# Will this change to a Trainium2 kernel pass its check?

The kernel runs 3 model parts in a row (beit, qwen317, starcoder3) on the 8 cores of one Trainium2 chip. It is written with Tile and Bass and kept as a source tree under src/, which a build step joins into one file. The check builds it, runs it in the instruction-level simulator with the race detector on, and compares the outputs with a reference. The source before the change passes.

## The change

~~~diff
--- a/src/beit/attn.py
+++ b/src/beit/attn.py
@@ -1,6 +1,6 @@
 from src.beit import load
 from src.beit.config import ORDER, TILES
-from src.common import exchange, stream
+from src.common import clock, exchange, stream
 from src.common.kit import ACT, FREE, MAX
 UNITS = 2 * TILES
 SEMS = ("a_s", "a_max", "a_exp", "a_rec", "a_pt", "a_pd", "a_pa", "a_av", "a_mix", "a_sent")
@@ -9,6 +9,7 @@
     return (s["a_pa"], (u + 1) // 4) if u % 4 == 3 else (s["a_pd"], u + 1 - (u + 1) // 4)
 def pe(k):
     nc, s, p, pT, v = k.nc.tensor, k.sem, k.sb("b_p"), k.sb("b_pT"), k.sb("b_v")
+    clock.spin(k, 3, 6)
     nc.wait_ge(s["l_qe"], 2 * TILES)
     nc.wait_ge(s["l_ve"], TILES)
     stream.landed(k, nc, load.TOEP)
--- a/src/beit/fold.py
+++ b/src/beit/fold.py
@@ -10,14 +10,14 @@
         stream.landed(k, engine, load.WQKV + m)
 def scale_pool(k):
     nc, s = k.nc.gpsimd, k.sem
-    nc.wait_ge(s["c_d"], VECS)
+    nc.wait_ge(s["c_d"], VECS[0])
     ready(k, nc)
     for j in range(FT):
         if j not in ON_ACT:
             nc.tensor_scalar(k.sb("b_wf")[:, j, :], k.sb("b_wqkv")[:, j, :], column(k, "beit_g_a", j), 0.0, MUL, ADD).then_inc(s["w_pool"], 1)
 def scale_act(k):
     nc, s = k.nc.scalar, k.sem
-    nc.wait_ge(s["c_d"], VECS)
+    nc.wait_ge(s["c_d"], VECS[0])
     ready(k, nc)
     for j in ON_ACT:
         nc.activation(k.sb("b_wf")[:, j, :], k.sb("b_wqkv")[:, j, :], ACT.Copy, scale=column(k, "beit_g_a", j)).then_inc(s["w_act"], 1)
@@ -36,7 +36,7 @@
     nc.matmul(k.bank(2)[:, 0:128], k.sb("b_one")[0:1, :], k.sb("b_vrow")[0:1, :], start=True, stop=True).then_inc(s["w_b"], 1)
 def first_dve(k):
     nc, s = k.nc.vector, k.sem
-    nc.wait_ge(s["c_d"], VECS)
+    nc.wait_ge(s["c_d"], VECS[0])
     nc.tensor_copy(k.sb("b_bab")[:], column(k, "beit_b_a", 0, 8)).then_inc(s["w_d"], 1)
     nc.memset(k.sb("b_one")[0:1, :], 1.0)
 def bias_dve(k):
--- a/src/beit/ln1.py
+++ b/src/beit/ln1.py
@@ -1,6 +1,6 @@
 from src.beit import fold, load
 from src.beit.config import FT, TILES
-from src.common import stream
+from src.common import clock, consts, stream
 from src.common.counts import ROOT_LN1, STAT_LN1
 from src.common.kit import ACT, ADD, MUL, SUB
 SEMS = ("l_st", "l_hn", "l_tr", "l_ev", "l_qk", "l_v", "l_qe", "l_ve")
@@ -20,10 +20,16 @@
             nc.reciprocal(rs[:, n : n + 1], rs[:, n : n + 1]).then_inc(s["flip"], 1)
             nc.wait_ge(s["flip"], ROOT_LN1 + n + 1)
             nc.tensor_scalar(h[:, n, :], x[:, n, :], mv[:, n, 0:1], rs[:, n : n + 1], SUB, MUL).then_inc(s["l_hn"], 1)
+        if i == 0:
+            consts.vecs_dve(k, 0)
+            fold.first_dve(k)
         if i == 1:
             fold.bias_dve(k)
         if i == 2:
             fold.value_dve(k)
+        if i == TILES + 3:
+            consts.vecs_dve(k, 1)
+            consts.vecs_dve(k, 2)
         if i >= 4:
             n = i - 4
             nc.wait_ge(s["l_v"], n + 1)
@@ -62,6 +68,12 @@
             t.then_inc(s["l_tr"], 1)
         if i == 0:
             fold.bias_pe(k)
+            clock.spin(k, 7, 4)
+        if i == TILES:
+            nc.wait_ge(s["w_d"], 5)
+            consts.pe(k, 1)
+            consts.pe(k, 2)
+            clock.spin(k, 3, 4)
         if i >= 1:
             n = i - 1
             if n == 0:
--- a/src/beit/load.py
+++ b/src/beit/load.py
@@ -27,7 +27,7 @@
     return k.ins[name][:, :].rearrange("(j p) c -> p j c", p=128)
 def small_dve(k):
     nc, s = k.nc.vector, k.sem["b_pre"]
-    nc.wait_ge(k.sem["c_d"], VECS)
+    nc.wait_ge(k.sem["c_d"], VECS[1])
     nc.tensor_copy(k.sb("b_lsmT")[:], column(k, "beit_ls_m", 0, 8)).then_inc(s, 1)
     nc.tensor_tensor(k.sb("b_bdl")[:], column(k, "beit_b_down", 0, 8), column(k, "beit_ls_m", 0, 8), MUL).then_inc(s, 1)
 
--- a/src/beit/oproj.py
+++ b/src/beit/oproj.py
@@ -29,6 +29,7 @@
             t.then_inc(s["o_p"], 1)
 def residual_pool(k):
     nc, s, xb = k.nc.gpsimd, k.sem["o_xb"], k.sb("b_xb")
+    nc.wait_ge(k.sem["l_ve"], TILES)
     for n in range(7):
         stream.landed(k, nc, load.SMALL + n)
     nc.tensor_tensor(xb[:], k.sb("b_bo")[:], k.sb("b_lsa")[:], MUL).then_inc(s, 1)
--- a/src/beit/plan.py
+++ b/src/beit/plan.py
@@ -6,7 +6,7 @@
                        ("b_wup", (128, 8, 512), BF), ("b_wdown", (128, 4, 1024), BF))
     folded, _ = stack(W1 + 35_328, ("b_wf", (128, 8, 384), BF), ("b_bvb", (128, 128), F32), ("b_vrow", (1, 128), F32), ("b_one", (1, 128), F32), ("b_bab", (128, 8), BF),
                       ("b_kb", (128, 1), F32))
-    packs, _ = stack(ACTS + 40_960, ("vec_rows0", (128, 128), BF), ("vec_rows1", (128, 128), BF))
+    packs, _ = stack(ACTS + 40_960, ("vec_rows0", (128, 128), BF), ("vec_rows1", (128, 128), BF), ("vec_rows2", (128, 128), BF))
     first, _ = stack(ACTS, ("b_x", (128, 5, 1024), BF), ("b_hT", (128, 8, 640), BF))
     attn, end = stack(ACTS + 20_480, ("b_qT", (128, 640), BF), ("b_kT", (128, 640), BF), ("b_v", (128, 5, 128), BF),
                       ("b_p", (128, 2, 640), BF), ("b_pT", (128, 2, 640), BF), ("b_mix", (128, 5, 128), BF))
--- a/src/common/consts.py
+++ b/src/common/consts.py
@@ -1,17 +1,18 @@
 from concourse import mybir
 from src.common.kit import ADD, BF, F32, FREE
 PACKS = (
-    (("beit_g_a", 8), ("beit_b_a", 8), ("beit_b_q", 1), ("beit_b_k", 1), ("beit_g_m", 8), ("beit_b_m", 8), ("beit_b_up", 4),
-     ("beit_b_down", 8), ("beit_ls_m", 8)),
+    (("beit_g_a", 8), ("beit_b_a", 8), ("beit_b_q", 1), ("beit_b_k", 1)),
+    (("beit_g_m", 8), ("beit_b_m", 8), ("beit_b_up", 4), ("beit_b_down", 8), ("beit_ls_m", 8)),
     (("qwen317_g_a", 16), ("qwen317_g_m", 16), ("starcoder3_g_m", 24), ("starcoder3_b_m", 24), ("starcoder3_b_up", 6)),
 )
 WIDTH = tuple(sum(n for _, n in pack) for pack in PACKS)
-SEMS = ("c_pool", "c_d", "c_v0", "c_v1", "c_p")
-VECS = 10
+SEMS = ("c_pool", "c_d", "c_v0", "c_v1", "c_v2", "c_p")
+VECS = (7, 8, 9)
+PLACE = ((7, 0), (2, 0), (2, 64))
 MASKED = -1e30
 def rows():
     return [("ident", (128, 128), BF), ("flip", (128, 128), BF), ("pick", (128, 16), BF), ("spread", (128, 240), BF), ("ident32", (128, 128), F32), ("ones", (128, 128), BF),
-            ("vecs0", (128, WIDTH[0]), F32), ("vecs1", (128, WIDTH[1]), F32),
+            *((f"vecs{p}", (128, w), F32) for p, w in enumerate(WIDTH)),
             ("mask", (128, 128), BF), ("warm", (128, 8), F32), ("ones32", (128, 1), F32), ("twos32", (128, 1), F32), ("eps6", (128, 1), F32), ("eps5", (128, 1), F32)]
 def column(k, name, j, n=1):
     for p, pack in enumerate(PACKS):
@@ -21,44 +22,41 @@
                 return k.sb(f"vecs{p}")[:, at + j : at + j + n]
             at += count
     raise KeyError(name)
-def loads_act(k):
-    for p, pack in enumerate(PACKS):
-        at = 0
-        k.nc.scalar.wait_ge(k.sem["c_pool"], p + 1)
-        for name, n in pack:
-            src = k.ins[name][:].rearrange("(j f) -> j f", f=128)
-            k.nc.scalar.dma_start(out=k.sb(f"vec_rows{p}")[at : at + n, :], in_=src).then_inc(k.sem[f"c_v{p}"], 16)
-            at += n
+def loads(k, engine, p):
+    at = 0
+    for name, n in PACKS[p]:
+        src = k.ins[name][:].rearrange("(j f) -> j f", f=128)
+        engine.dma_start(out=k.sb(f"vec_rows{p}")[at : at + n, :], in_=src).then_inc(k.sem[f"c_v{p}"], 16)
+        at += n
 def pool(k):
     nc, s = k.nc.gpsimd, k.sem["c_pool"]
-    for p in range(2):
-        nc.memset(k.sb(f"vec_rows{p}")[:], 0.0).then_inc(s, 1)
     for name in ("ident", "flip", "mask"):
         nc.memset(k.sb(name)[:], 0.0).then_inc(s, 1)
-    nc.wait_ge(s, 5)
     differ, least = mybir.AluOpType.not_equal, mybir.AluOpType.is_ge
-    for name, step, base, op, fill in (("ident", -1, 0, differ, 1.0), ("flip", 1, -127, differ, 1.0), ("mask", -1, 0, least, MASKED)):
+    for n, (name, step, base, op, fill) in enumerate((("ident", -1, 0, differ, 1.0), ("flip", 1, -127, differ, 1.0), ("mask", -1, 0, least, MASKED))):
         t = k.sb(name)[:]
+        nc.wait_ge(s, n + 1)
         nc.affine_select(out=t, in_=t, pattern=[[step, 128]], compare_op=op, fill=fill, base=base, channel_multiplier=1).then_inc(s, 1)
 def dve(k):
     nc, s = k.nc.vector, k.sem
     for name, value in (("eps6", 1e-6), ("eps5", 1e-5), ("ones", 1.0), ("ones32", 1.0), ("twos32", 2.0), ("spread", 0.0)):
         nc.memset(k.sb(name)[:], value).then_inc(s["c_d"], 1)
+def turned(k, p):
+    return k.bank_bf(PLACE[p][0])[:, PLACE[p][1] : PLACE[p][1] + WIDTH[p]]
+def vecs_dve(k, p):
+    k.nc.vector.wait_ge(k.sem["c_p"], 3 if p else 1)
+    k.nc.vector.tensor_copy(k.sb(f"vecs{p}")[:], turned(k, p)).then_inc(k.sem["c_d"], 1)
 def dve_late(k):
     nc, s, ident = k.nc.vector, k.sem, k.sb("ident")
-    nc.wait_ge(s["c_pool"], 6)
+    nc.wait_ge(s["c_pool"], 4)
     nc.tensor_copy(k.sb("ident32")[:], ident[:]).then_inc(s["c_d"], 1)
     with k.nc.allow_low_precision("sums of zeros and one 1 are exact"):
         nc.tensor_reduce(k.sb("pick")[:], ident[:].rearrange("p (r q) -> p q r", q=16), axis=FREE, op=ADD).then_inc(s["c_d"], 1)
-    nc.wait_ge(s["c_d"], 8)
+    nc.wait_ge(s["c_d"], 11)
     nc.tensor_copy(k.sb("spread")[:, 112:128], k.sb("pick")[:]).then_inc(s["c_d"], 1)
-    for p in range(2):
-        nc.wait_ge(s["c_p"], p + 1)
-        nc.tensor_copy(k.sb(f"vecs{p}")[:], k.bank_bf(6 + p)[:, 0 : WIDTH[p]]).then_inc(s["c_d"], 1)
-def pe(k):
-    nc, s = k.nc.tensor, k.sem
-    nc.wait_ge(s["c_pool"], 6)
-    for p, pack in enumerate(PACKS):
-        nc.wait_ge(s[f"c_v{p}"], 16 * len(pack))
-        nc.transpose(k.bank_bf(6 + p)[:, 0:128], k.sb(f"vec_rows{p}")[:], k.sb("ident")[:]).then_inc(s["c_p"], 1)
+def pe(k, p):
+    nc, s, n = k.nc.tensor, k.sem, WIDTH[p]
+    nc.wait_ge(s["c_pool"], 4)
+    nc.wait_ge(s[f"c_v{p}"], 16 * len(PACKS[p]))
+    nc.transpose(turned(k, p), k.sb(f"vec_rows{p}")[0:n, :], k.sb("ident")[0:n, 0:n]).then_inc(s["c_p"], 1)
 
--- a/src/main.py
+++ b/src/main.py
@@ -17,7 +17,6 @@
 from src.qwen import oproj as q_oproj
 from src.qwen import plan as q_plan
 from src.qwen import qkv as q_qkv
-from src.star import load as s_load
 from src.star import mlp as s_mlp
 from src.star import norm as s_norm
 from src.star import plan as s_plan
@@ -50,9 +49,7 @@
         k.y2_all = nc.dram_tensor("y2_all", [256, 3072], BF)
         k.sem = sems.take(tc, LOCAL, REMOTE)
         with tc.tile_critical(name="layers"):
-            stream.issue(k, b_load.loads(k, pid), 0)
-            q_load.small_sp(k)
-            stream.issue(k, q_load.loads(k) + s_load.loads(k), b_load.END)
+            schedule.sp(k, pid)
             schedule.pe(k)
             schedule.act(k)
             schedule.dve(k)
--- a/src/schedule.py
+++ b/src/schedule.py
@@ -5,20 +5,21 @@
 from src.beit import mlp as b_mlp
 from src.beit import oproj as b_oproj
 from src.beit import tail as b_tail
-from src.common import clock, consts, mlp
+from src.common import clock, consts, mlp, stream
 from src.qwen import attn as q_attn
 from src.qwen import load as q_load
 from src.qwen import mlp as q_mlp
 from src.qwen import oproj as q_oproj
 from src.qwen import qkv as q_qkv
+from src.star import load as s_load
 from src.star import mlp as s_mlp
 from src.star import norm as s_norm
 Q, S = q_mlp.M, s_mlp.M
 def pe(k):
-    k.nc.tensor.wait_ge(k.sem["c_pool"], 6)
-    clock.spin(k, 3, 4)
-    consts.pe(k)
-    clock.spin(k, 3, 8)
+    k.nc.tensor.wait_ge(k.sem["c_pool"], 4)
+    clock.spin(k, 3, 6)
+    consts.pe(k, 0)
+    clock.spin(k, 3, 3)
     b_ln1.pe(k)
     b_attn.pe(k)
     b_oproj.pe(k)
@@ -75,7 +76,7 @@
             s_norm.rows_pe(k, 1)
     s_mlp.sum_pe(k, 1)
 def act(k):
-    consts.loads_act(k)
+    consts.loads(k, k.nc.scalar, 0)
     b_ln1.act(k)
     b_attn.act(k)
     b_oproj.act(k)
@@ -129,10 +130,9 @@
     mlp.down_act(k, S, 1)
 def dve(k):
     consts.dve(k)
+    b_ln1.dve(k)
     consts.dve_late(k)
     b_load.small_dve(k)
-    b_fold.first_dve(k)
-    b_ln1.dve(k)
     b_attn.dve(k)
     b_oproj.dve(k)
     for a in range(5):
@@ -214,4 +214,12 @@
     s_mlp.rows_pool(k, 0)
     mlp.down_pool(k, S, 1)
     s_mlp.rows_pool(k, 1)
+def sp(k, pid):
+    beit = b_load.loads(k, pid)
+    stream.issue(k, beit[: b_load.SMALL], 0)
+    consts.loads(k, k.nc.sync, 1)
+    consts.loads(k, k.nc.sync, 2)
+    stream.issue(k, beit[b_load.SMALL :], b_load.SMALL)
+    q_load.small_sp(k)
+    stream.issue(k, q_load.loads(k) + s_load.loads(k), b_load.END)
 
~~~

## Review

The diff's hunks in src/beit/ln1.py insert consts.vecs_dve, fold.first_dve and consts.pe into the loops of dve and pe. Which waits and increments stand around these insertions on each engine, and which PSUM banks do the surrounding transposes and matmuls use?

~~~text
$ cat -n src/beit/ln1.py | sed -n '1,80p'
1	from src.beit import fold, load
2	from src.beit.config import FT, TILES
3	from src.common import stream
4	from src.common.counts import ROOT_LN1, STAT_LN1
5	from src.common.kit import ACT, ADD, MUL, SUB
6	SEMS = ("l_st", "l_hn", "l_tr", "l_ev", "l_qk", "l_v", "l_qe", "l_ve")
7	def dve(k):
8	    nc, s = k.nc.vector, k.sem
9	    x, h, bn, mv, rs = k.sb("b_x"), k.sb("b_h"), k.sb("b_bn"), k.sb("b_mv"), k.sb("b_rs")
10	    for i in range(TILES + 4):
11	        if i < TILES:
12	            stream.landed(k, nc, load.X[i])
13	            for c in range(2):
14	                nc.bn_stats(out=bn[:, i, c, :], in_=x[:, i, c * 512 : (c + 1) * 512]).then_inc(s["l_st"], 1)
15	            nc.wait_ge(s["l_st"], 2 * i + 2)
16	            nc.bn_aggr(out=mv[:, i, :], in_=bn[:, i, :, :]).then_inc(s["stat"], 1)
17	        if 1 <= i <= TILES:
18	            n = i - 1
19	            nc.wait_ge(s["root"], ROOT_LN1 + n + 1)
20	            nc.reciprocal(rs[:, n : n + 1], rs[:, n : n + 1]).then_inc(s["flip"], 1)
21	            nc.wait_ge(s["flip"], ROOT_LN1 + n + 1)
22	            nc.tensor_scalar(h[:, n, :], x[:, n, :], mv[:, n, 0:1], rs[:, n : n + 1], SUB, MUL).then_inc(s["l_hn"], 1)
23	        if i == 1:
24	            fold.bias_dve(k)
25	        if i == 2:
26	            fold.value_dve(k)
27	        if i >= 4:
28	            n = i - 4
29	            nc.wait_ge(s["l_v"], n + 1)
30	            if n == 0:
31	                nc.wait_ge(s["w_d"], 5)
32	            nc.tensor_tensor(k.sb("b_v")[:, n, :], k.bank(6 + n % 2)[:, 0:128], k.sb("b_bvb")[:], ADD).then_inc(s["l_ve"], 1)
33	def act(k):
34	    nc, s, hT = k.nc.scalar, k.sem, k.sb("b_hT")
35	    for i in range(TILES + 3):
36	        if i < TILES:
37	            nc.wait_ge(s["stat"], STAT_LN1 + i + 1)
38	            nc.activation(k.sb("b_rs")[:, i : i + 1], k.sb("b_mv")[:, i, 1:2], ACT.Sqrt, bias=k.sb("eps6")[:]).then_inc(s["root"], 1)
39	        if i == 1:
40	            fold.scale_act(k)
41	        if 2 <= i <= TILES + 1:
42	            n = i - 2
43	            nc.wait_ge(s["l_tr"], n + 1)
44	            nc.activation(hT[:, :, n * 128 : (n + 1) * 128], k.bank_bf(n % 2).rearrange("p (j t) -> p j t", j=FT), ACT.Copy).then_inc(s["l_ev"], 1)
45	        if i >= 3:
46	            n = i - 3
47	            ps, at = k.bank(4 + n % 2), slice(n * 128, (n + 1) * 128)
48	            nc.wait_ge(s["l_qk"], 2 * n + 2)
49	            if n == 0:
50	                nc.wait_ge(s["w_d"], 3)
51	            nc.activation(k.sb("b_qT")[:, at], ps[:, 0:128], ACT.Identity, bias=k.sb("b_q8")[:], scale=0.125).then_inc(s["l_qe"], 1)
52	            nc.activation(k.sb("b_kT")[:, at], ps[:, 128:256], ACT.Identity, bias=k.sb("b_kb")[:]).then_inc(s["l_qe"], 1)
53	def pe(k):
54	    nc, s, h, hT, w = k.nc.tensor, k.sem, k.sb("b_h"), k.sb("b_hT"), k.sb("b_wf")
55	    for i in range(TILES + 1):
56	        if i < TILES:
57	            nc.wait_ge(s["l_hn"], i + 1)
58	            if i >= 2:
59	                nc.wait_ge(s["l_ev"], i - 1)
60	            for j in range(FT):
61	                t = nc.transpose(k.bank_bf(i % 2)[:, j * 128 : (j + 1) * 128], h[:, i, j * 128 : (j + 1) * 128], k.sb("ident")[:])
62	            t.then_inc(s["l_tr"], 1)
63	        if i == 0:
64	            fold.bias_pe(k)
65	        if i >= 1:
66	            n = i - 1
67	            if n == 0:
68	                nc.wait_ge(s["w_pool"], FT - len(fold.ON_ACT))
69	                nc.wait_ge(s["w_act"], len(fold.ON_ACT))
70	            nc.wait_ge(s["l_ev"], n + 1)
71	            if n >= 2:
72	                nc.wait_ge(s["l_qe"], 2 * (n - 1))
73	                nc.wait_ge(s["l_ve"], n - 1)
74	            at = slice(n * 128, (n + 1) * 128)
75	            for m in range(3):
76	                for j in range(FT):
77	                    wj, hj = w[:, j, m * 128 : (m + 1) * 128], hT[:, j, at]
78	                    out = k.bank(6 + n % 2)[:, 0:128] if m == 2 else k.bank(4 + n % 2)[:, m * 128 : (m + 1) * 128]
79	                    mm = nc.matmul(out, hj if m == 2 else wj, wj if m == 2 else hj, start=j == 0, stop=j == FT - 1)
80	                mm.then_inc(s["l_v" if m == 2 else "l_qk"], 1)
~~~

The loop lines show that the l_v matmuls use banks 6 and 7 (line 78), the transposes banks 0 and 1 (line 61), and that value_dve runs at i == 2 on vector. Pack 0 now lands in bank 7, packs 1 and 2 in bank 2, and a spin is put behind fold.bias_pe. Which banks does fold.bias_pe write, who reads them, and which increments make up w_d 5?

~~~text
$ cat -n src/beit/fold.py | sed -n '1,65p'
1	from src.beit import load
2	from src.beit.config import FT
3	from src.common import stream
4	from src.common.consts import VECS, column
5	from src.common.kit import ACT, ADD, F32, MUL
6	SEMS = ("w_pool", "w_act", "w_b", "w_d")
7	ON_ACT = (1, 3, 5, 7)
8	def ready(k, engine, n=3):
9	    for m in range(n):
10	        stream.landed(k, engine, load.WQKV + m)
11	def scale_pool(k):
12	    nc, s = k.nc.gpsimd, k.sem
13	    nc.wait_ge(s["c_d"], VECS)
14	    ready(k, nc)
15	    for j in range(FT):
16	        if j not in ON_ACT:
17	            nc.tensor_scalar(k.sb("b_wf")[:, j, :], k.sb("b_wqkv")[:, j, :], column(k, "beit_g_a", j), 0.0, MUL, ADD).then_inc(s["w_pool"], 1)
18	def scale_act(k):
19	    nc, s = k.nc.scalar, k.sem
20	    nc.wait_ge(s["c_d"], VECS)
21	    ready(k, nc)
22	    for j in ON_ACT:
23	        nc.activation(k.sb("b_wf")[:, j, :], k.sb("b_wqkv")[:, j, :], ACT.Copy, scale=column(k, "beit_g_a", j)).then_inc(s["w_act"], 1)
24	def bias_pe(k):
25	    nc, s, w, b = k.nc.tensor, k.sem, k.sb("b_wqkv"), k.sb("b_bab")
26	    nc.wait_ge(s["w_d"], 1)
27	    ready(k, nc)
28	    for n in range(2):
29	        for j in range(FT):
30	            mm = nc.matmul(k.bank(3)[:, n : n + 1], w[:, j, n * 128 : (n + 1) * 128], b[:, j : j + 1], start=j == 0, stop=j == FT - 1)
31	    mm.then_inc(s["w_b"], 1)
32	    for j in range(FT):
33	        mm = nc.matmul(k.bank(3)[0:1, 128:256], b[:, j : j + 1], w[:, j, 256:384], start=j == 0, stop=j == FT - 1)
34	    mm.then_inc(s["w_b"], 1)
35	    nc.wait_ge(s["w_d"], 4)
36	    nc.matmul(k.bank(2)[:, 0:128], k.sb("b_one")[0:1, :], k.sb("b_vrow")[0:1, :], start=True, stop=True).then_inc(s["w_b"], 1)
37	def first_dve(k):
38	    nc, s = k.nc.vector, k.sem
39	    nc.wait_ge(s["c_d"], VECS)
40	    nc.tensor_copy(k.sb("b_bab")[:], column(k, "beit_b_a", 0, 8)).then_inc(s["w_d"], 1)
41	    nc.memset(k.sb("b_one")[0:1, :], 1.0)
42	def bias_dve(k):
43	    nc, s = k.nc.vector, k.sem
44	    nc.wait_ge(s["w_b"], 2)
45	    nc.tensor_scalar(k.sb("b_q8")[:], k.bank(3)[:, 0:1], column(k, "beit_b_q", 0), 0.125, ADD, MUL).then_inc(s["w_d"], 1)
46	    nc.tensor_scalar(k.sb("b_kb")[:], k.bank(3)[:, 1:2], column(k, "beit_b_k", 0), 0.0, ADD, ADD).then_inc(s["w_d"], 1)
47	    nc.tensor_copy(k.sb("b_vrow")[0:1, :], k.bank(3)[0:1, 128:256]).then_inc(s["w_d"], 1)
48	def value_dve(k):
49	    nc, s = k.nc.vector, k.sem
50	    nc.wait_ge(s["w_b"], 3)
51	    stream.landed(k, nc, load.BV)
52	    nc.tensor_tensor(k.sb("b_bvb")[:], k.bank(2)[:, 0:128], k.sb("b_bv")[:], ADD).then_inc(s["w_d"], 1)
~~~

The new counts of c_d are VECS (7, 8, 9) with 12 increments in all, and c_pool falls from 8 increments to 6, as the diff of src/common/consts.py shows. Which lines in src/ wait for c_d, c_pool, c_p or VECS, and which use ident32, pick, spread, flip or mask, which dve_late and pool fill?

~~~text
$ grep -rnE 'c_d"|c_pool"|VECS|"c_p"|"c_v|"ident32"|"pick"|"spread"|sb\("flip"\)|sb\("mask"\)|vec_rows|def spin' src
src/qwen/attn.py:24:        nc.matmul(diag, k.sb("ident")[:], k.sb("mask")[:], start=True, stop=False)
src/schedule.py:18:    k.nc.tensor.wait_ge(k.sem["c_pool"], 6)
src/common/clock.py:1:def spin(k, bank, count):
src/common/rows.py:3:        mm = k.nc.tensor.matmul(ps[:, n * 16 : (n + 1) * 16], recv[:, n * 128 : (n + 1) * 128], k.sb("pick")[:], start=True, stop=True)
src/common/consts.py:9:SEMS = ("c_pool", "c_d", "c_v0", "c_v1", "c_p")
src/common/consts.py:10:VECS = 10
src/common/consts.py:13:    return [("ident", (128, 128), BF), ("flip", (128, 128), BF), ("pick", (128, 16), BF), ("spread", (128, 240), BF), ("ident32", (128, 128), F32), ("ones", (128, 128), BF),
src/common/consts.py:27:        k.nc.scalar.wait_ge(k.sem["c_pool"], p + 1)
src/common/consts.py:30:            k.nc.scalar.dma_start(out=k.sb(f"vec_rows{p}")[at : at + n, :], in_=src).then_inc(k.sem[f"c_v{p}"], 16)
src/common/consts.py:33:    nc, s = k.nc.gpsimd, k.sem["c_pool"]
src/common/consts.py:35:        nc.memset(k.sb(f"vec_rows{p}")[:], 0.0).then_inc(s, 1)
src/common/consts.py:45:    for name, value in (("eps6", 1e-6), ("eps5", 1e-5), ("ones", 1.0), ("ones32", 1.0), ("twos32", 2.0), ("spread", 0.0)):
src/common/consts.py:46:        nc.memset(k.sb(name)[:], value).then_inc(s["c_d"], 1)
src/common/consts.py:49:    nc.wait_ge(s["c_pool"], 6)
src/common/consts.py:50:    nc.tensor_copy(k.sb("ident32")[:], ident[:]).then_inc(s["c_d"], 1)
src/common/consts.py:52:        nc.tensor_reduce(k.sb("pick")[:], ident[:].rearrange("p (r q) -> p q r", q=16), axis=FREE, op=ADD).then_inc(s["c_d"], 1)
src/common/consts.py:53:    nc.wait_ge(s["c_d"], 8)
src/common/consts.py:54:    nc.tensor_copy(k.sb("spread")[:, 112:128], k.sb("pick")[:]).then_inc(s["c_d"], 1)
src/common/consts.py:56:        nc.wait_ge(s["c_p"], p + 1)
src/common/consts.py:57:        nc.tensor_copy(k.sb(f"vecs{p}")[:], k.bank_bf(6 + p)[:, 0 : WIDTH[p]]).then_inc(s["c_d"], 1)
src/common/consts.py:60:    nc.wait_ge(s["c_pool"], 6)
src/common/consts.py:62:        nc.wait_ge(s[f"c_v{p}"], 16 * len(pack))
src/common/consts.py:63:        nc.transpose(k.bank_bf(6 + p)[:, 0:128], k.sb(f"vec_rows{p}")[:], k.sb("ident")[:]).then_inc(s["c_p"], 1)
src/beit/tail.py:15:        mm = nc.matmul(bank(k, a)[:, j * 16 : (j + 1) * 16], k.sb("b_recv")[:, a, j * 128 : (j + 1) * 128], k.sb("pick")[:, 0:16], start=True, stop=True)
src/beit/attn.py:38:        nc.matmul(ps[:, lo:hi], k.sb("flip")[:], k.sb("b_toep")[:, r, u0 + lo : u0 + hi], start=True, stop=False)
src/beit/plan.py:9:    packs, _ = stack(ACTS + 40_960, ("vec_rows0", (128, 128), BF), ("vec_rows1", (128, 128), BF))
src/beit/fold.py:4:from src.common.consts import VECS, column
src/beit/fold.py:13:    nc.wait_ge(s["c_d"], VECS)
src/beit/fold.py:20:    nc.wait_ge(s["c_d"], VECS)
src/beit/fold.py:39:    nc.wait_ge(s["c_d"], VECS)
src/beit/load.py:3:from src.common.consts import VECS, column
src/beit/load.py:30:    nc.wait_ge(k.sem["c_d"], VECS)
src/beit/oproj.py:27:        t = nc.transpose(k.bank(6 + j // HALF)[:, j % HALF * OWN : (j % HALF + 1) * OWN], k.sb("b_x1")[:, j * 128 : (j + 1) * 128], k.sb("ident32")[0:OWN, 0:OWN])
src/star/mlp.py:47:            sel = k.sb("spread")[:, 112 - 16 * j : 240 - 16 * j]
~~~

src/beit/fold.py shows bias_pe in banks 3 and 2, read by bias_dve and value_dve; the w_d increments of first_dve, bias_dve and value_dve come to 1 + 3 + 1 = 5; the wait for w_d 5 thus covers bank 2. Hazards to settle: vec_rows2, third in the stack at ACTS + 40_960, may meet another tile, readers of vecs1 and vecs2 may come too early, and the queue on sync or the wait in residual_pool may block. What lies at those bytes in src/beit/plan.py?

~~~text
$ cat -n src/beit/plan.py | sed -n '1,50p'
1	from src.common.arena import stack
2	from src.common.kit import BF, F32
3	from src.common.layout import ACTS, TAIL, W1
4	def plan():
5	    weights, _ = stack(W1, ("b_toep", (128, 2, 1152), BF), ("b_wqkv", (128, 8, 384), BF), ("b_wo", (128, 8, 1024), BF),
6	                       ("b_wup", (128, 8, 512), BF), ("b_wdown", (128, 4, 1024), BF))
7	    folded, _ = stack(W1 + 35_328, ("b_wf", (128, 8, 384), BF), ("b_bvb", (128, 128), F32), ("b_vrow", (1, 128), F32), ("b_one", (1, 128), F32), ("b_bab", (128, 8), BF),
8	                      ("b_kb", (128, 1), F32))
9	    packs, _ = stack(ACTS + 40_960, ("vec_rows0", (128, 128), BF), ("vec_rows1", (128, 128), BF))
10	    first, _ = stack(ACTS, ("b_x", (128, 5, 1024), BF), ("b_hT", (128, 8, 640), BF))
11	    attn, end = stack(ACTS + 20_480, ("b_qT", (128, 640), BF), ("b_kT", (128, 640), BF), ("b_v", (128, 5, 128), BF),
12	                      ("b_p", (128, 2, 640), BF), ("b_pT", (128, 2, 640), BF), ("b_mix", (128, 5, 128), BF))
13	    assert end == ACTS + 30_720
14	    ring, _ = stack(ACTS + 30_720, ("b_h", (128, 5, 1024), BF))
15	    mlp, _ = stack(ACTS, ("b_h2T_all", (128, 8, 8, 80), BF), ("b_recv", (128, 5, 1024), BF), ("b_part", (128, 5, 1024), BF),
16	                   ("b_hidT", (128, 4, 640), BF), ("b_h2", (80, 1024), BF), ("b_h2T", (128, 8, 80), BF))
17	    keep, end = stack(ACTS + 40_960, ("b_x1", (80, 1024), F32), ("b_xb", (80, 1024), F32), ("b_bo", (80, 1024), BF),
18	                      ("b_lsa", (80, 1024), BF), ("b_mixo", (80, 1024), BF), ("b_mixT", (128, 8, 80), BF), ("b_bv", (128, 128), BF),
19	                      ("b_xown", (80, 1024), BF), ("b_bn", (128, 5, 2, 6), F32), ("b_mv", (128, 5, 2), F32), ("b_rs", (128, 5), F32),
20	                      ("b_nmax", (128, 10), F32), ("b_sum", (128, 10), F32), ("b_rec", (128, 10), F32), ("b_q8", (128, 1), F32),
21	                      ("b_bdl", (128, 8), F32), ("b_lsmT", (128, 8), F32), ("b_xbT", (128, 5, 8, 16), F32), ("b_y0T", (128, 5, 128), BF),
22	                      ("b_ytmp", (128, 2, 8, 16), F32), ("b_ysq", (128, 2, 128), BF), ("b_y0", (128, 5, 128), BF))
23	    assert end <= TAIL, end - ACTS
24	    return weights + packs + folded + first + attn + ring + mlp + keep
~~~

vec_rows0 to vec_rows2 take 768 bytes a partition at ACTS + 40_960, inside the 4096 bytes of b_x1 (line 17); b_h ends at 30_720 + 10_240, so within this plan only b_x1 shares these bytes. b_wf lies over b_wdown, so its load likely waits. In src/beit/load.py, which loads stand before SMALL on sync, and does one wait for work that needs packs 1 and 2?

~~~text
$ cat -n src/beit/load.py | sed -n '1,50p'
1	import concourse.bass as bass
2	from src.beit.config import ORDER, SLOT, TILES
3	from src.common.consts import VECS, column
4	from src.common.kit import ADD, MUL
5	WQKV, BV, SMALL, TOEP, WO, WUP, WDOWN, END = 2, 8, 9, 16, 17, 19, 20, 21
6	X = (0, 1, 5, 6, 7)
7	SEMS = ("b_pre",)
8	def loads(k, pid):
9	    x, wq = k.ins["beit_x"], k.sb("b_wqkv")
10	    tiles = [(k.sb("b_x")[:, i, :], x[i * 128 : (i + 1) * 128, :], None) for i in range(TILES)]
11	    weights = [(wq[:, :, n * 128 : (n + 1) * 128], rows(k, f"beit_w_{name}"), None) for n, name in enumerate(("q", "k", "v"))]
12	    out = tiles[:2] + weights + tiles[2:]
13	    out.append((k.sb("b_bv")[:], k.ins["beit_b_v"][:].partition_broadcast(128), None))
14	    out += [(k.sb(name)[:], k.ins[src][:].partition_broadcast(80), None) for name, src in (("b_bo", "beit_b_o"), ("b_lsa", "beit_ls_a"))]
15	    for i in ORDER:
16	        a = SLOT[i]
17	        out.append((k.sb("b_xown")[a * 16 : (a + 1) * 16, :], x[bass.ds(pid * 16 + i * 128, 16), :], None))
18	    bias = k.ins["beit_pos_bias"]
19	    out.append((k.sb("b_toep")[:], bass.AP(bias[:, :].tensor, 0, [[1, 128], [1279, 2], [1, 1152]]), None))
20	    wo = rows(k, "beit_w_o")
21	    out += [(k.sb("b_wo")[:, j : j + 4, :], wo[:, j : j + 4, :], None) for j in (0, 4)]
22	    out.append((k.sb("b_wup")[:], rows(k, "beit_w_up"), None))
23	    out.append((k.sb("b_wdown")[:], rows(k, "beit_w_down"), (("l_qe", 2 * TILES), ("l_ve", TILES))))
24	    assert len(out) == END
25	    return out
26	def rows(k, name):
27	    return k.ins[name][:, :].rearrange("(j p) c -> p j c", p=128)
28	def small_dve(k):
29	    nc, s = k.nc.vector, k.sem["b_pre"]
30	    nc.wait_ge(k.sem["c_d"], VECS)
31	    nc.tensor_copy(k.sb("b_lsmT")[:], column(k, "beit_ls_m", 0, 8)).then_inc(s, 1)
32	    nc.tensor_tensor(k.sb("b_bdl")[:], column(k, "beit_b_down", 0, 8), column(k, "beit_ls_m", 0, 8), MUL).then_inc(s, 1)
~~~

All nine loads ahead of SMALL carry None as wait (lines 10 to 13), and b_wdown, which waits for l_qe and l_ve, stands at index 20, behind the packs; no credit holds sync at those nine. The list is now issued in slices with 0 and SMALL as start. How does src/common/stream.py turn that start into semaphores and counts for landed, and does it pace the DMAs?

~~~text
$ cat -n src/common/stream.py | sed -n '1,40p'
1	from src.common.sems import RING
2	def names():
3	    return [f"ring{n}" for n in range(RING)]
4	def issue(k, loads, first):
5	    sp = k.nc.sync
6	    for n, (out, src, credit) in enumerate(loads, first):
7	        if n >= RING:
8	            sp.wait_ge(k.sem[f"ring{n % RING}"], 16 * (n // RING))
9	        for name, count in credit or ():
10	            sp.wait_ge(k.sem[name], count)
11	        sp.dma_start(out=out, in_=src).then_inc(k.sem[f"ring{n % RING}"], 16)
12	def landed(k, engine, n):
13	    engine.wait_ge(k.sem[f"ring{n % RING}"], 16 * (n // RING + 1))
~~~

issue numbers the ring from its start argument, so slices at 0 and SMALL leave the counts of landed as they were, and its waits are for earlier ring entries or credits. Next hazard: vecs1 and vecs2 are now copied in the last turn of ln1.dve. Which lines in src/ read column or vecs, which write b_x1, and where do spin and bank 2, 3 or 7 appear?

~~~text
$ grep -rnE 'column\(|"b_x1"|"vecs|clock\.spin|k\.bank(_bf)?\(([^)]*[237]|n|a|b)|residual_pool|bank = ' src
src/qwen/mlp.py:22:            mm = nc.matmul(k.bank(u % 2)[:, n * 128 : (n + 1) * 128], w, k.sb("q_h2_all")[:, a, :, j * 16 : (j + 1) * 16], start=j == 0, stop=j == FT - 1)
src/qwen/mlp.py:29:    nc.activation(k.sb("m_silu")[:, u % 2, :], k.bank(u % 2)[:, 0:CHUNK], ACT.Silu).then_inc(s["m_s"], 1)
src/qwen/mlp.py:34:    nc.tensor_tensor(out, k.bank(u % 2)[:, CHUNK : 2 * CHUNK], k.sb("m_silu")[:, u % 2, :], MUL).then_inc(s["m_h"], 1)
src/qwen/attn.py:12:        t = nc.transpose(k.bank_bf(2)[:, h * 128 : (h + 1) * 128], k.sb("q_qk")[:, a, h, :], k.sb("ident")[:])
src/qwen/attn.py:20:        ps = k.bank(3)[:, g * 256 : g * 256 + 128 * (a + 1)]
src/qwen/attn.py:50:    nc.tensor_copy(k.sb("q_qkT")[:, a, :, :], k.bank_bf(2)[:, 0:384].rearrange("p (h t) -> p h t", h=3)).then_inc(s["q_td"], 1)
src/qwen/attn.py:57:    nc.tensor_reduce(mx, k.bank(3)[:, 0:512].rearrange("p (g r) -> p g r", g=2)[:, :, 0 : 128 * (a + 1)], axis=FREE, op=MAX, negate=True).then_inc(s["q_sd"], 1)
src/qwen/attn.py:66:        nc.activation(k.sb("q_p")[:, a, g, 0 : 128 * (a + 1)], k.bank(3)[:, g * 256 : g * 256 + 128 * (a + 1)], ACT.Exp, bias=small[:, MX + n : MX + n + 1],
src/qwen/qkv.py:31:        mm = nc.matmul(k.bank(a), k.sb(f"q_hT{a}")[:, j, :], k.sb("q_wqkv")[:, j, :], start=j == 0, stop=j == FT - 1)
src/qwen/qkv.py:46:    nc.activation(k.sb("q_un")[:, a, :], k.bank(a), ACT.Copy, scale=small[:, RS + a : RS + a + 1]).then_inc(s["q_un"], 1)
src/qwen/oproj.py:45:    rows.add_up(k, k.bank(3), k.sb("q_recv_o")[:, a, :], FT).then_inc(s["x_p"], 1)
src/qwen/oproj.py:49:    nc.matmul(k.bank(3)[:, 256:272], k.sb("ones32")[:].to_broadcast([128, 128]), k.sb("r_tok")[:, a, 0:16], start=True, stop=True).then_inc(s["x_p"], 1)
src/qwen/oproj.py:54:    nc.tensor_tensor(x1.rearrange("p (n c) -> p n c", n=2), k.bank(3)[:, 0:256].rearrange("p (n c) -> p n c", n=2), y0, ADD).then_inc(s["x_d"], 1)
src/qwen/oproj.py:56:    gain = rows.each_token(column(k, "qwen317_g_m", 0, FT), FT)
src/qwen/oproj.py:65:    nc.activation(k.sb("r_rs")[:, a, :], k.bank(3)[:, 256:272], ACT.Sqrt, bias=k.sb("eps6")[:], scale=1.0 / D).then_inc(s["root"], 1)
src/schedule.py:19:    clock.spin(k, 3, 4)
src/schedule.py:21:    clock.spin(k, 3, 8)
src/schedule.py:185:    b_oproj.residual_pool(k)
src/common/clock.py:4:        k.nc.tensor.matmul(k.bank(bank), ident, ident.unsqueeze(1).to_broadcast([128, 4, 128]), start=True, stop=True)
src/common/consts.py:14:            ("vecs0", (128, WIDTH[0]), F32), ("vecs1", (128, WIDTH[1]), F32),
src/common/consts.py:16:def column(k, name, j, n=1):
src/common/consts.py:21:                return k.sb(f"vecs{p}")[:, at + j : at + j + n]
src/common/consts.py:57:        nc.tensor_copy(k.sb(f"vecs{p}")[:], k.bank_bf(6 + p)[:, 0 : WIDTH[p]]).then_inc(s["c_d"], 1)
src/beit/tail.py:18:    return k.bank((0, 1, 3, 4, 5)[a])
src/beit/tail.py:47:        op = nc.tensor_tensor(rows.tiles(out[:, n, :]), rows.tiles(k.sb("b_y0T")[:, a, :]), rows.each_token(column(k, "qwen317_g_a", 8 * n, 8), 8), MUL)
src/beit/tail.py:61:    nc.transpose(k.bank_bf(6 + a % 2)[:, 0:128], k.sb("b_y0T")[:, a, :], k.sb("ident")[:]).then_inc(s["t_p"], 1)
src/beit/tail.py:65:    nc.activation(k.sb("b_y0")[:, a, :], k.bank_bf(6 + a % 2)[:, 0:128], ACT.Copy).then_inc(s["t_a"], 1)
src/beit/mlp.py:23:                    mm = nc.matmul(k.bank(2 * m + n)[:, 0 : (a1 - a0) * 128], k.sb("b_wup")[:, j, m * 128 : (m + 1) * 128], rhs, start=j == 0, stop=j == FT - 1)
src/beit/mlp.py:31:            nc.activation(k.sb("b_hidT")[:, m, a0 * 128 : a1 * 128], k.bank(2 * m + n)[:, 0 : (a1 - a0) * 128], ACT.Gelu_apprx_tanh,
src/beit/mlp.py:32:                          bias=column(k, "beit_b_up", m)).then_inc(s["u_g"], 1)
src/beit/attn.py:36:    ps, at, u0 = k.bank(2 * r, 2), slice(r * 64, r * 64 + 64), 512 - 128 * i
src/beit/attn.py:46:            nc.tensor_reduce(k.sb("b_nmax")[:, u : u + 1], k.bank(2 * (u % 2), 2)[:, 0:640], axis=FREE, op=MAX, negate=True).then_inc(s["a_max"], 1)
src/beit/attn.py:55:                nc.tensor_copy(k.sb("b_pT")[:, n % 2, :], k.bank_bf(4 + n % 2)[:, 0:640]).then_inc(s["a_pd"], 1)
src/beit/attn.py:63:            nc.activation(k.sb("b_p")[:, u % 2, :], k.bank(2 * (u % 2), 2)[:, 0:640], ACT.Exp, bias=k.sb("b_nmax")[:, u : u + 1],
src/beit/attn.py:74:            nc.activation(k.sb("b_mix")[:, n // 2, n % 2 * 64 : n % 2 * 64 + 64], k.bank(6 + n % 2)[:, 0:64], ACT.Copy,
src/beit/plan.py:17:    keep, end = stack(ACTS + 40_960, ("b_x1", (80, 1024), F32), ("b_xb", (80, 1024), F32), ("b_bo", (80, 1024), BF),
src/beit/fold.py:17:            nc.tensor_scalar(k.sb("b_wf")[:, j, :], k.sb("b_wqkv")[:, j, :], column(k, "beit_g_a", j), 0.0, MUL, ADD).then_inc(s["w_pool"], 1)
src/beit/fold.py:23:        nc.activation(k.sb("b_wf")[:, j, :], k.sb("b_wqkv")[:, j, :], ACT.Copy, scale=column(k, "beit_g_a", j)).then_inc(s["w_act"], 1)
src/beit/fold.py:30:            mm = nc.matmul(k.bank(3)[:, n : n + 1], w[:, j, n * 128 : (n + 1) * 128], b[:, j : j + 1], start=j == 0, stop=j == FT - 1)
src/beit/fold.py:33:        mm = nc.matmul(k.bank(3)[0:1, 128:256], b[:, j : j + 1], w[:, j, 256:384], start=j == 0, stop=j == FT - 1)
(74 lines in all)
~~~

The cut list names beit_b_up in src/beit/mlp.py:32 and qwen317_g_a in src/beit/tail.py:47 as readers, and spin covers 4 times 128 columns of its bank (src/common/clock.py:4); the list was cut, so b_x1's writer stays open. The change also adds one semaphore and one constant tile. Which limits, sizes, asserts, b_x1 uses and remaining column readers do src/common, src/beit, src/star and src/qwen hold?

~~~text
$ grep -rnE 'assert |RING =|LOCAL =|column\(k, "(beit_g_m|beit_b_m|star|qwen)|consts\.rows|def (take|stack)|TAIL =|ACTS =|CONSTS|align|sb\("b_x1"\)|alloc_semaphore|for name, shape|// 32|W1 =' src
src/qwen/plan.py:7:    assert end == ACTS
src/qwen/plan.py:12:    assert end <= W1 + 27_136, end - W1
src/qwen/plan.py:15:    assert end == W2
src/qwen/plan.py:23:    assert end <= ACTS + 58_880, end - ACTS
src/qwen/load.py:20:    assert len(out) == END - WQKV
src/qwen/oproj.py:56:    gain = rows.each_token(column(k, "qwen317_g_m", 0, FT), FT)
src/main.py:13:from src.common.layout import CONSTS, W1
src/main.py:33:LOCAL = [*stream.names(), *counts.SEMS, *consts.SEMS, *b_load.SEMS, *b_fold.SEMS, *b_ln1.SEMS, *b_attn.SEMS, *b_oproj.SEMS, *b_mlp.SEMS, *b_tail.SEMS, *q_load.SEMS, *q_qkv.SEMS, *q_attn.SEMS, *q_oproj.SEMS,
src/main.py:39:    base = -(-nc.sbuf_base // 32) * 32
src/main.py:42:        rows, end = arena.stack(CONSTS, *consts.rows())
src/main.py:43:        assert end <= W1, end
src/common/arena.py:13:        for name, shape, dtype, offset in plan:
src/common/arena.py:14:            assert offset % 32 == 0 and offset + nbytes(shape, dtype) <= SIZE, (name, offset, nbytes(shape, dtype))
src/common/arena.py:15:            assert name not in self.tensors, name
src/common/arena.py:17:def stack(offset, *rows):
src/common/arena.py:19:    for name, shape, dtype in rows:
src/common/arena.py:21:        offset += -(-nbytes(shape, dtype) // 32) * 32
src/common/layout.py:1:CONSTS = 0
src/common/layout.py:2:W1 = 3_328
src/common/layout.py:4:ACTS = W2 + 98_304
src/common/layout.py:5:TAIL = ACTS + 66_176
src/common/sems.py:1:RING = 6
src/common/sems.py:2:def take(tc, local, remote):
src/common/sems.py:3:    sems = {name: tc.alloc_semaphore(name) for name in local}
src/common/sems.py:4:    sems |= {name: tc.alloc_semaphore(name, fresh=True) for name in remote}
src/beit/tail.py:47:        op = nc.tensor_tensor(rows.tiles(out[:, n, :]), rows.tiles(k.sb("b_y0T")[:, a, :]), rows.each_token(column(k, "qwen317_g_a", 8 * n, 8), 8), MUL)
src/beit/plan.py:13:    assert end == ACTS + 30_720
src/beit/plan.py:23:    assert end <= TAIL, end - ACTS
src/beit/load.py:24:    assert len(out) == END
src/beit/oproj.py:27:        t = nc.transpose(k.bank(6 + j // HALF)[:, j % HALF * OWN : (j % HALF + 1) * OWN], k.sb("b_x1")[:, j * 128 : (j + 1) * 128], k.sb("ident32")[0:OWN, 0:OWN])
src/beit/oproj.py:45:    nc, s, x1, xb = k.nc.vector, k.sem, k.sb("b_x1"), k.sb("b_xb")
src/beit/oproj.py:67:        nc.tensor_scalar(k.sb("b_h2T")[:, j, :], k.bank_bf(4)[:, j * OWN : (j + 1) * OWN], column(k, "beit_g_m", j), column(k, "beit_b_m", j), MUL, ADD).then_inc(s["o_d"], 1)
src/beit/oproj.py:82:    nc.activation(k.sb("b_h2")[:, 512:1024], k.sb("b_x1")[:, 512:1024], ACT.Identity, bias=k.sb("b_rs")[0:OWN, 1:2], scale=k.sb("b_rs")[0:OWN, 0:1]).then_inc(s["o_a"], 1)
src/beit/oproj.py:86:                      bias=column(k, "beit_b_m", HALF + j), scale=column(k, "beit_g_m", HALF + j)).then_inc(s["o_a"], 1)
src/build.py:87:            assert isinstance(n.ctx, ast.Load) and n.lineno == n.end_lineno, f"{at}: not supported"
src/star/norm.py:74:        gain = rows.each_token(column(k, "starcoder3_g_m", lo, hi - lo), hi - lo)
src/star/norm.py:78:    nc.tensor_tensor(rows.tiles(h), rows.tiles(g), rows.each_token(column(k, "starcoder3_b_m", 0, FT), FT), ADD).then_inc(s["f_d"], 1)
src/star/mlp.py:31:        op = nc.activation(k.sb("m_hid")[:, a, m, :], k.bank(n % 2)[:, m % 2 * 128 : m % 2 * 128 + 128], ACT.Gelu_apprx_tanh, bias=column(k, "starcoder3_b_up", m))
src/star/plan.py:6:    assert end <= W2
src/star/plan.py:8:    assert end <= W2 + 24_576
(42 lines in all)
~~~

The constants come to 2208 + 96 + 160 + 352 = 2816 bytes with 32-byte rounding (src/common/arena.py:21), under W1 = 3_328; the column readers beyond ln1 stand in load (small_dve), oproj, mlp, tail and later layers, and b_x1's write is not yet printed. residual_pool now waits for l_ve TILES. What stands before and after it on gpsimd in src/schedule.py, and does scale_pool come first?

~~~text
$ cat -n src/schedule.py | sed -n '176,200p'
176	    s_norm.moments_dve(k, 1)
177	    s_norm.norm_dve(k, 1)
178	    mlp.down_dve(k, S, 0)
179	    s_mlp.rows_dve(k, 0)
180	    mlp.down_dve(k, S, 1)
181	    s_mlp.rows_dve(k, 1)
182	def pool(k):
183	    consts.pool(k)
184	    b_fold.scale_pool(k)
185	    b_oproj.residual_pool(k)
186	    b_attn.pool(k)
187	    b_oproj.pool(k)
188	    q_load.tables_pool(k)
189	    for a in range(5):
190	        b_mlp.down_pool(k, a)
191	        if a in (2, 3):
192	            b_tail.early_pool(k, a - 2)
193	    for a in (0, 1):
194	        b_tail.square_pool(k, a)
195	    q_qkv.value_pool(k, 0)
196	    for a in (0, 1):
197	        b_tail.rows_pool(k, a)
198	    q_qkv.value_pool(k, 1)
199	    for a in (2, 3, 4):
200	        b_tail.rows_pool(k, a)
~~~

Pool runs consts.pool, scale_pool, then residual_pool (lines 183 to 185), so the wait for l_ve comes after pool's share of b_wf and before attn.pool. The import of s_load leaves src/main.py, where the grep cut the LOCAL list at line 33. Does a use of s_load remain there, and in what order does main place the constants and emit the engines?

~~~text
$ cat -n src/main.py | sed -n '1,62p'
1	from concourse import mybir
2	from src import schedule
3	from src.beit import attn as b_attn
4	from src.beit import fold as b_fold
5	from src.beit import ln1 as b_ln1
6	from src.beit import load as b_load
7	from src.beit import mlp as b_mlp
8	from src.beit import oproj as b_oproj
9	from src.beit import plan as b_plan
10	from src.beit import tail as b_tail
11	from src.common import arena, consts, counts, exchange, mlp, sems, stream
12	from src.common.kit import BF, Kit
13	from src.common.layout import CONSTS, W1
14	from src.qwen import attn as q_attn
15	from src.qwen import load as q_load
16	from src.qwen import mlp as q_mlp
17	from src.qwen import oproj as q_oproj
18	from src.qwen import plan as q_plan
19	from src.qwen import qkv as q_qkv
20	from src.star import load as s_load
21	from src.star import mlp as s_mlp
22	from src.star import norm as s_norm
23	from src.star import plan as s_plan
24	ALL = ("core_a", "core_b", "hbm")
25	def input_shard_spec():
26	    spec = {f"beit_w_{n}": (None, ALL) for n in ("q", "k", "v", "up")}
27	    spec |= {f"beit_b_{n}": (ALL,) for n in ("q", "k", "v", "up")}
28	    spec |= {"beit_pos_bias": (ALL, None), "beit_w_down": (ALL, None)}
29	    spec |= {f"qwen317_w_{n}": (None, ALL) for n in ("q", "k", "v", "gate", "up")}
30	    spec |= {f"qwen317_w_{n}": (ALL, None) for n in ("o", "down")}
31	    spec |= {"starcoder3_w_up": (None, ALL), "starcoder3_b_up": (ALL,), "starcoder3_w_down": (ALL, None)}
32	    return spec
33	LOCAL = [*stream.names(), *counts.SEMS, *consts.SEMS, *b_load.SEMS, *b_fold.SEMS, *b_ln1.SEMS, *b_attn.SEMS, *b_oproj.SEMS, *b_mlp.SEMS, *b_tail.SEMS, *q_load.SEMS, *q_qkv.SEMS, *q_attn.SEMS, *q_oproj.SEMS,
34	         *q_mlp.SEMS, *mlp.SEMS, *s_norm.SEMS, *s_mlp.SEMS]
35	REMOTE = [*b_attn.REMOTE, *b_oproj.REMOTE, *b_mlp.REMOTE, *b_tail.REMOTE, *q_oproj.REMOTE, *mlp.REMOTE, *s_norm.REMOTE, *s_mlp.REMOTE]
36	SENDS = {"a_sent": 5, "h_sent": 4, "d_sent": 5, "y_sent": 4, "p_sent": 6, "sent": 5 + 2 + 2 + 4 + 6}
37	def tile_stack_beit_qwen317_starcoder3_kernel(tc, ins, outs):
38	    nc = tc.nc
39	    base = -(-nc.sbuf_base // 32) * 32
40	    with nc.sbuf_tensor([128, arena.SIZE], mybir.dt.uint8) as slab:
41	        plan = arena.Arena(nc, slab, base, arena.psum_tensor(nc))
42	        rows, end = arena.stack(CONSTS, *consts.rows())
43	        assert end <= W1, end
44	        for part in (rows, b_plan.plan(), q_plan.plan(), s_plan.plan()):
45	            plan.place(part)
46	        k = Kit(tc, ins, outs, plan)
47	        pid = nc.partition_id()
48	        k.y0_all = nc.dram_tensor("y0_all", [640, 1024], BF)
49	        k.y1_all = nc.dram_tensor("y1_all", [256, 2048], BF)
50	        k.y2_all = nc.dram_tensor("y2_all", [256, 3072], BF)
51	        k.sem = sems.take(tc, LOCAL, REMOTE)
52	        with tc.tile_critical(name="layers"):
53	            stream.issue(k, b_load.loads(k, pid), 0)
54	            q_load.small_sp(k)
55	            stream.issue(k, q_load.loads(k) + s_load.loads(k), b_load.END)
56	            schedule.pe(k)
57	            schedule.act(k)
58	            schedule.dve(k)
59	            schedule.pool(k)
60	            for name, n in (("y0_in0", 32), ("y0_in1", 48), ("y1_in", 64), ("y2_in", 96)):
61	                nc.gpsimd.wait_ge(k.sem[name], n)
62	            for name, n in SENDS.items():
~~~

In src/main.py s_load is used at line 55 alone, which the diff replaces, and qwen and star loads follow b_wdown's wait for l_ve on sync. Open is b_x1 over vec_rows0 to vec_rows2, and ident32, vecs1 and pick filled later. In src/beit/oproj.py, what orders the write of b_x1, the transposes with ident32 and the beit_g_m readers, and on which engine does each run?

~~~text
$ cat -n src/beit/oproj.py | sed -n '14,88p'
14	    nc.wait_ge(s["a_in"], exchange.LANDED * TILES)
15	    turn(nc, (k.bank_bf(0), k.bank_bf(1)), mixo, ident, s["o_p"])
16	    nc.wait_ge(s["o_d"], 1)
17	    nc.wait_ge(s["o_a"], 1)
18	    for n in range(2):
19	        for j in range(FT):
20	            if n == 0 and j % HALF == 0:
21	                stream.landed(k, nc, load.WO + j // HALF)
22	            mm = nc.matmul(k.bank(2 + n)[0:OWN, :], k.sb("b_mixT")[:, j, :], k.sb("b_wo")[:, j, n * 512 : (n + 1) * 512], start=j == 0, stop=j == FT - 1)
23	        mm.then_inc(s["o_p"], 1)
24	    turn(nc, (k.bank_bf(4), k.bank_bf(5)), h2, ident, s["o_p"], ((s["o_d"], 9), (s["o_a"], 2)))
25	    nc.wait_ge(s["o_d"], 6)
26	    for j in range(FT):
27	        t = nc.transpose(k.bank(6 + j // HALF)[:, j % HALF * OWN : (j % HALF + 1) * OWN], k.sb("b_x1")[:, j * 128 : (j + 1) * 128], k.sb("ident32")[0:OWN, 0:OWN])
28	        if j % HALF == HALF - 1:
29	            t.then_inc(s["o_p"], 1)
30	def residual_pool(k):
31	    nc, s, xb = k.nc.gpsimd, k.sem["o_xb"], k.sb("b_xb")
32	    for n in range(7):
33	        stream.landed(k, nc, load.SMALL + n)
34	    nc.tensor_tensor(xb[:], k.sb("b_bo")[:], k.sb("b_lsa")[:], MUL).then_inc(s, 1)
35	    nc.wait_ge(s, 1)
36	    nc.tensor_tensor(xb[:], xb[:], k.sb("b_xown")[:], ADD).then_inc(s, 1)
37	def turn(nc, banks, src, ident, done, ready=None):
38	    for j in range(FT):
39	        if ready and j % HALF == 0:
40	            nc.wait_ge(*ready[j // HALF])
41	        t = nc.transpose(banks[j // HALF][:, j % HALF * OWN : (j % HALF + 1) * OWN], src[:, j * 128 : (j + 1) * 128], ident[0:OWN, 0:OWN])
42	        if j % HALF == HALF - 1:
43	            t.then_inc(done, 1)
44	def dve(k):
45	    nc, s, x1, xb = k.nc.vector, k.sem, k.sb("b_x1"), k.sb("b_xb")
46	    bn, mv, rs = k.sb("b_bn")[0:OWN], k.sb("b_mv")[0:OWN], k.sb("b_rs")[0:OWN]
47	    nc.wait_ge(s["o_p"], 1)
48	    nc.tensor_copy(k.sb("b_mixT")[:, 0:HALF, :], k.bank_bf(0)[:, 0 : HALF * OWN].rearrange("p (j t) -> p j t", t=OWN)).then_inc(s["o_d"], 1)
49	    nc.wait_ge(s["o_xb"], 2)
50	    for n in range(2):
51	        at = slice(n * 512, (n + 1) * 512)
52	        nc.wait_ge(s["o_p"], 3 + n)
53	        nc.tensor_tensor(x1[:, at], k.bank(2 + n)[0:OWN, :], k.sb("b_lsa")[:, at], MUL).then_inc(s["o_d"], 1)
54	        nc.wait_ge(s["o_d"], 3 * n + 2)
55	        nc.tensor_tensor(x1[:, at], x1[:, at], xb[:, at], ADD).then_inc(s["o_d"], 1)
56	        nc.wait_ge(s["o_d"], 3 * n + 3)
57	        nc.bn_stats(out=bn[:, 0, n, :], in_=x1[:, at]).then_inc(s["o_d"], 1)
58	    nc.wait_ge(s["o_d"], 7)
59	    nc.bn_aggr(out=mv[:, 0, :], in_=bn[:, 0, :, :]).then_inc(s["stat"], 1)
60	    nc.wait_ge(s["root"], ROOT_LN2 + 1)
61	    nc.reciprocal(rs[:, 0:1], rs[:, 0:1]).then_inc(s["flip"], 1)
62	    nc.wait_ge(s["flip"], ROOT_LN2 + 1)
63	    nc.scalar_tensor_tensor(rs[:, 1:2], mv[:, 0, 0:1], -1.0, rs[:, 0:1], MUL, MUL).then_inc(s["o_d"], 1)
64	    nc.tensor_scalar(k.sb("b_h2")[:, 0:512], x1[:, 0:512], mv[:, 0, 0:1], rs[:, 0:1], SUB, MUL).then_inc(s["o_d"], 1)
65	    nc.wait_ge(s["o_p"], 5)
66	    for j in range(HALF):
67	        nc.tensor_scalar(k.sb("b_h2T")[:, j, :], k.bank_bf(4)[:, j * OWN : (j + 1) * OWN], column(k, "beit_g_m", j), column(k, "beit_b_m", j), MUL, ADD).then_inc(s["o_d"], 1)
68	    for h in range(2):
69	        nc.wait_ge(s["o_p"], 7 + h)
70	        src = k.bank(6 + h)[:, 0 : HALF * OWN].rearrange("p (j a q) -> p a j q", j=HALF, q=16)
71	        out = k.sb("b_xbT")[:, :, h * HALF : (h + 1) * HALF, :]
72	        for a in range(TILES):
73	            bias = k.sb("b_bdl")[:, h * HALF : (h + 1) * HALF].unsqueeze(2).to_broadcast([128, HALF, 16])
74	            nc.tensor_tensor(out[:, a, :, :], src[:, a, :, :], bias, ADD).then_inc(s["o_d"], 1)
75	def act(k):
76	    nc, s = k.nc.scalar, k.sem
77	    nc.wait_ge(s["o_p"], 2)
78	    nc.activation(k.sb("b_mixT")[:, HALF:FT, :], k.bank_bf(1)[:, 0 : HALF * OWN].rearrange("p (j t) -> p j t", t=OWN), ACT.Copy).then_inc(s["o_a"], 1)
79	    nc.wait_ge(s["stat"], STAT_LN2 + 1)
80	    nc.activation(k.sb("b_rs")[0:OWN, 0:1], k.sb("b_mv")[0:OWN, 0, 1:2], ACT.Sqrt, bias=k.sb("eps6")[0:OWN]).then_inc(s["root"], 1)
81	    nc.wait_ge(s["o_d"], 8)
82	    nc.activation(k.sb("b_h2")[:, 512:1024], k.sb("b_x1")[:, 512:1024], ACT.Identity, bias=k.sb("b_rs")[0:OWN, 1:2], scale=k.sb("b_rs")[0:OWN, 0:1]).then_inc(s["o_a"], 1)
83	    nc.wait_ge(s["o_p"], 6)
84	    for j in range(HALF):
85	        nc.activation(k.sb("b_h2T")[:, HALF + j, :], k.bank_bf(5)[:, j * OWN : (j + 1) * OWN], ACT.Identity,
86	                      bias=column(k, "beit_b_m", HALF + j), scale=column(k, "beit_g_m", HALF + j)).then_inc(s["o_a"], 1)
87	def pool(k):
88	    for p in range(FT // PIECE):
~~~

b_x1 is written on vector (line 53) after o_p 3, which the tensor engine reaches behind the pack transposes; the column readers at lines 67 and 86 wait for o_p 5 and 6. Open is bank 2, copied by vector at i == 8, and bank 3, spun before attn. In src/beit/attn.py, which waits precede the first writes of banks 2 and 3?

~~~text
$ cat -n src/beit/attn.py | sed -n '1,78p'
1	from src.beit import load
2	from src.beit.config import ORDER, TILES
3	from src.common import exchange, stream
4	from src.common.kit import ACT, FREE, MAX
5	UNITS = 2 * TILES
6	SEMS = ("a_s", "a_max", "a_exp", "a_rec", "a_pt", "a_pd", "a_pa", "a_av", "a_mix", "a_sent")
7	REMOTE = ("a_in",)
8	def emptied(s, u):
9	    return (s["a_pa"], (u + 1) // 4) if u % 4 == 3 else (s["a_pd"], u + 1 - (u + 1) // 4)
10	def pe(k):
11	    nc, s, p, pT, v = k.nc.tensor, k.sem, k.sb("b_p"), k.sb("b_pT"), k.sb("b_v")
12	    nc.wait_ge(s["l_qe"], 2 * TILES)
13	    nc.wait_ge(s["l_ve"], TILES)
14	    stream.landed(k, nc, load.TOEP)
15	    scores(k, 0)
16	    scores(k, 1)
17	    for u in range(UNITS):
18	        r = u % 2
19	        nc.wait_ge(s["a_exp"], u + 1)
20	        if u >= 2:
21	            nc.wait_ge(*emptied(s, u - 2))
22	        t = k.bank_bf(4 + r)
23	        for c in range(TILES):
24	            tr = nc.transpose(t[:, c * 128 : (c + 1) * 128], p[:, r, c * 128 : (c + 1) * 128], k.sb("ident")[:])
25	        tr.then_inc(s["a_pt"], 1)
26	        if u + 2 < UNITS:
27	            scores(k, u + 2)
28	        nc.wait_ge(*emptied(s, u))
29	        if u >= 2:
30	            nc.wait_ge(s["a_mix"], u - 1)
31	        for c in range(TILES):
32	            mm = nc.matmul(k.bank(6 + r)[:, 0:64], pT[:, r, c * 128 : (c + 1) * 128], v[:, c, r * 64 : r * 64 + 64], start=c == 0, stop=c == TILES - 1)
33	        mm.then_inc(s["a_av"], 1)
34	def scores(k, u):
35	    nc, i, r = k.nc.tensor, ORDER[u // 2], u % 2
36	    ps, at, u0 = k.bank(2 * r, 2), slice(r * 64, r * 64 + 64), 512 - 128 * i
37	    for lo, hi in ((0, 512), (512, 640)):
38	        nc.matmul(ps[:, lo:hi], k.sb("flip")[:], k.sb("b_toep")[:, r, u0 + lo : u0 + hi], start=True, stop=False)
39	        mm = nc.matmul(ps[:, lo:hi], k.sb("b_qT")[at, i * 128 : (i + 1) * 128], k.sb("b_kT")[at, lo:hi], start=False, stop=True)
40	    mm.then_inc(k.sem["a_s"], 1)
41	def dve(k):
42	    nc, s = k.nc.vector, k.sem
43	    for u in range(UNITS + 1):
44	        if u < UNITS:
45	            nc.wait_ge(s["a_s"], u + 1)
46	            nc.tensor_reduce(k.sb("b_nmax")[:, u : u + 1], k.bank(2 * (u % 2), 2)[:, 0:640], axis=FREE, op=MAX, negate=True).then_inc(s["a_max"], 1)
47	        if u >= 1:
48	            n = u - 1
49	            nc.wait_ge(s["a_exp"], n + 1)
50	            nc.reciprocal(k.sb("b_rec")[:, n : n + 1], k.sb("b_sum")[:, n : n + 1]).then_inc(s["a_rec"], 1)
51	            if n % 4 != 3:
52	                nc.wait_ge(s["a_pt"], n + 1)
53	                if n >= 2:
54	                    nc.wait_ge(s["a_av"], n - 1)
55	                nc.tensor_copy(k.sb("b_pT")[:, n % 2, :], k.bank_bf(4 + n % 2)[:, 0:640]).then_inc(s["a_pd"], 1)
56	def act(k):
57	    nc, s = k.nc.scalar, k.sem
58	    for u in range(UNITS + 2):
59	        if u < UNITS:
60	            nc.wait_ge(s["a_max"], u + 1)
61	            if u >= 2:
62	                nc.wait_ge(s["a_pt"], u - 1)
63	            nc.activation(k.sb("b_p")[:, u % 2, :], k.bank(2 * (u % 2), 2)[:, 0:640], ACT.Exp, bias=k.sb("b_nmax")[:, u : u + 1],
64	                          accum_out=k.sb("b_sum")[:, u : u + 1]).then_inc(s["a_exp"], 1)
65	        if 1 <= u <= UNITS and u % 4 == 0:
66	            n = u - 1
67	            nc.wait_ge(s["a_pt"], n + 1)
68	            nc.wait_ge(s["a_av"], n - 1)
69	            nc.activation(k.sb("b_pT")[:, 1, :], k.bank_bf(5)[:, 0:640], ACT.Copy).then_inc(s["a_pa"], 1)
70	        if u >= 2:
71	            n = u - 2
72	            nc.wait_ge(s["a_av"], n + 1)
73	            nc.wait_ge(s["a_rec"], n + 1)
74	            nc.activation(k.sb("b_mix")[:, n // 2, n % 2 * 64 : n % 2 * 64 + 64], k.bank(6 + n % 2)[:, 0:64], ACT.Copy,
75	                          scale=k.sb("b_rec")[:, n : n + 1]).then_inc(s["a_mix"], 1)
76	def pool(k):
77	    for a in range(TILES):
78	        k.nc.gpsimd.wait_ge(k.sem["a_mix"], 2 * a + 2)
~~~

src/beit/attn.py shows that scores writes banks 0 to 3 first after l_qe 10 and l_ve 5 (lines 12 to 16), and vector issues the fifth l_ve behind the copies of vecs1 and vecs2. The number of semaphores the chip allows, with one more taken, was not read. Does the changed kernel pass the check?

## Verdict

1. The change splits the packs: pack 0 goes to bank 7 before ln1, packs 1 and 2 go to bank 2 in the last turn of ln1.pe. Before, dve_late copied both old packs from banks 6 and 7 ahead of ln1.
2. Bank 7: vector copies vecs0 at i == 0. The spin on bank 7 and the l_v matmul follow l_hn 1, which vector issues at i == 1.
3. Bank 2: value_dve reads it before w_d 5 (1 + 3 + 1, fold.py), for which PE now waits. scores overwrites it after l_ve 5, which follows both copies. Bank 3 is read by bias_dve before w_d 5 too.
4. Counts: c_d is 6 memsets, then 7, 8, 9 for the packs, 10, 11, 12 for dve_late, all on vector. c_pool 4 is three memsets plus ident on pool.
5. Cycle, the heaviest risk: vector at i == 8 waits for c_p 3, PE for c_v1 and c_v2. On sync these DMAs stand ahead of b_wdown, whose credit is l_qe and l_ve; the nine loads before carry no credit (load.py:10-13). w_d 5 comes at vector i == 2. residual_pool waits for l_ve behind scale_pool. No cycle results.
6. Memory: vec_rows take 768 bytes inside b_x1, written after o_p 3. Constants end at 2816, under 3328.
7. Later readers of vecs1 and ident32 in oproj follow vector's work. The semaphore limit stays open, with low weight. The kernel likely passes.

Forecast: passes.

## The check

~~~text
tile_stack_beit_qwen317_starcoder3.py: 34 modules, 1555 lines
Relative error of output 0 in the simulator: 3.369e-03
Relative error of output 1 in the simulator: 4.777e-03
Relative error of output 2 in the simulator: 5.354e-03
1 passed
~~~

## What the pass rests on

The check passed, as the verdict said, with the three relative errors printed. The order on sync carries the most weight: packs 1 and 2 stand ahead of b_wdown, whose credit waits for l_qe 10 and l_ve 5. Does the kernel stop with waits on l_qe and c_v1 when the two pack loads stand behind the rest of the beit loads?

schedule.sp issues packs 1 and 2 before the slice that holds b_wdown. The load of b_wdown makes sync wait for l_qe 10 and l_ve 5. At i == TILES ln1.pe waits for c_v1 and c_v2 ahead of the last matmuls, without which l_qe stays at 8 and l_ve at 4. With the packs behind that slice, sync waits for l_qe, the tensor engine for c_v1, vector for c_p 3 and gpsimd for l_ve, and the run should deadlock.

~~~diff
--- a/src/schedule.py
+++ b/src/schedule.py
@@ -217,9 +217,9 @@
 def sp(k, pid):
     beit = b_load.loads(k, pid)
     stream.issue(k, beit[: b_load.SMALL], 0)
+    stream.issue(k, beit[b_load.SMALL :], b_load.SMALL)
     consts.loads(k, k.nc.sync, 1)
     consts.loads(k, k.nc.sync, 2)
-    stream.issue(k, beit[b_load.SMALL :], b_load.SMALL)
     q_load.small_sp(k)
     stream.issue(k, q_load.loads(k) + s_load.loads(k), b_load.END)
 
~~~

The deadlock should name semaphores: sync waiting for l_qe, the tensor engine for c_v1, vector for c_p, scalar for l_qk and gpsimd for l_ve, likely on all 8 cores.

~~~text
tile_stack_beit_qwen317_starcoder3.py: 34 modules, 1555 lines
E   concourse.bass_interp.DeadlockException: Deadlock detected!
Core 1 deadlocked waiting for Sem129 (l_ve), sem=4 is_ge 5 in I-2853
Core 1 deadlocked waiting for Sem114 (c_v1), sem=0 is_ge 80 in I-558
Core 1 deadlocked waiting for Sem126 (l_qk), sem=8 is_ge 10 in I-2160
Core 1 deadlocked waiting for Sem128 (l_qe), sem=8 is_ge 10 in I-254
Core 1 deadlocked waiting for Sem116 (c_p), sem=1 is_ge 3 in I-2485
(cores stuck: [0, 1, 2, 3, 4, 5, 6, 7]; every core's waits and its program are in check.log)
1 failed
~~~

## Why

In src/schedule.py, sp issues packs 1 and 2 on sync ahead of the slice holding b_wdown, whose credit in src/beit/load.py is l_qe 10 and l_ve 5. In src/beit/ln1.py the tensor engine waits at i == TILES for c_v1 before its last matmuls, so that credit depends on the pack loads. With the packs behind that slice, all 8 cores deadlocked: the waits printed for core 1 show c_v1 at 0 of 80, l_qe at 8 of 10, l_ve at 4 of 5 and c_p at 1 of 3. The runs do not isolate the order of banks 2 and 7 or the wait for w_d 5. The kernel held where the pack loads did not stand behind sync's wait for l_qe, and deadlocked where packs needed to reach that count stood behind it.

Read before the verdict: src/beit/ln1.py:1-80, src/beit/fold.py:1-65, src/beit/plan.py:1-50, src/beit/load.py:1-50, src/common/stream.py:1-40, src/schedule.py:176-200, src/main.py:1-62, src/beit/oproj.py:14-88, src/beit/attn.py:1-78.
